# Will this change to a Trainium2 kernel pass its check?

The kernel runs 3 model parts in a row (ditl, santa, persimmon) on the 8 cores of one Trainium2 chip. It is written with Tile and Bass and kept as a source tree under src/, which a build step joins into one file. The check builds it, runs it in the instruction-level simulator with the race detector on, and compares the outputs with a reference. The source before the change passes.

## The change

~~~diff
--- a/src/persimmon/layer.py
+++ b/src/persimmon/layer.py
@@ -46,7 +46,11 @@
     softmax.spread(env, env.persimmon)
     def step(s, t):
         m = env.persimmon
-        values.sums(env, m, s) if t == 0 else values.part(env, m, s, t - 1)
+        if t == 0:
+            values.sums(env, m, s)
+        values.part(env, m, s, t)
+        if t == 2:
+            values.divide(env, m, s)
     return step
 def weigh_rest(env):
     values.finish(env, env.persimmon)
--- a/src/persimmon/values.py
+++ b/src/persimmon/values.py
@@ -1,4 +1,3 @@
-from src.common import warm
 from src.common.section import section
 from src.common.types import ADD, BF16, MUL
 def sums(env, m, s):
@@ -27,29 +26,27 @@
             last = nc.tensor.matmul(o[:, 16 * g : 16 * g + 16], v[:, g % 8, i * 128 : (i + 1) * 128], rhs, start=i == 0, stop=i == 3)
     s.pe.up(last)
     s.free(s.pe, v, m.px, env.arena.psum[1])
+def divide(env, m, s):
+    nc, o = env.nc, env.arena.bank(1)
+    half = lambda i: slice(64 * i, 64 * i + 64)
+    nc.vector.wait_ge(s.pe.sem, s.pe.n)
+    for i in range(2):
+        src = o[half(i), 0:384].rearrange("p (g k n) -> p g k n", k=2, n=8)[:, :, i, :]
+        s.dve.up(nc.vector.tensor_tensor(out=m.u[half(i)].rearrange("p (g n) -> p g n", n=8), in0=src, in1=m.rec[half(i)].rearrange("p (g n) -> p g n", n=8), op=MUL))
+    nc.vector.wait_ge(s.dve.sem, s.dve.n)
+    s.dve.up(nc.vector.tensor_tensor(out=m.u[0:64], in0=m.u[0:64], in1=m.vp[:], op=ADD))
+    s.free(s.dve, m.rec, m.vp, m.u, *env.arena.banks(0))
 def finish(env, m):
     nc, c, a = env.nc, env.consts, env.arena
-    o, out = a.bank(1), a.bank(3)[:, 0:96]
+    out = a.bank(3)[:, 0:96]
     half = lambda i: slice(64 * i, 64 * i + 64)
     with section(env, "c_values", 1) as s:
-        warm.one(env, 2)
-        part(env, m, s, 2)
-        nc.vector.wait_ge(s.pe.sem, s.pe.n)
-        for i in range(2):
-            src = o[half(i), 0:384].rearrange("p (g k n) -> p g k n", k=2, n=8)[:, :, i, :]
-            s.dve.up(nc.vector.tensor_tensor(out=m.u[half(i)].rearrange("p (g n) -> p g n", n=8), in0=src, in1=m.rec[half(i)].rearrange("p (g n) -> p g n", n=8), op=MUL))
-        nc.vector.wait_ge(s.dve.sem, s.dve.n)
-        n = s.dve.up(nc.vector.tensor_tensor(out=m.u[0:64], in0=m.u[0:64], in1=m.vp[:], op=ADD))
-        for _ in range(3):
-            warm.one(env, 2)
-        nc.tensor.wait_ge(s.dve.sem, n)
         for pair in range(2):
             for h in range(2):
                 at = 2 * pair + h
                 last = nc.tensor.matmul(out[half(h), 48 * pair : 48 * pair + 48], c.stack[:], m.u[:, at:192:4], start=True, stop=True)
         nc.scalar.wait_ge(s.pe.sem, s.pe.up(last))
         s.act.up(nc.scalar.copy(m.mix[:].rearrange("p r b -> p (r b)"), out))
-        s.free(s.pe, m.u, c.ones, c.blocks, c.stack, *a.banks(2))
-        s.free(s.dve, m.rec, m.vp, m.u, *a.banks(0))
+        s.free(s.pe, m.u, c.stack)
         s.free(s.act, m.mix, *a.banks(2))
 
--- a/src/santa/layer.py
+++ b/src/santa/layer.py
@@ -142,12 +142,14 @@
         down(env, cc, 1, 0, 2, persimmon.exponents(env))
         add_up(env, cc, 4, 0, 0, 1, sends=0)
         down(env, cc, 2, 0, 3, persimmon.weigh(env))
+        later = []
+        add_up(env, cc, 4, 0, 1, 0, later=later, sends=2)
         persimmon.weigh_rest(env)
         persimmon.mix(env, cc, 3)
-        add_up(env, cc, 4, 0, 1, 0, sends=2)
+        later.pop()()
         add_up(env, cc, 5, 0, 2, 1)
         add_up(env, cc, 6, 0, 3, 0)
-        warm.up(env, 5, 3, 1)
+        warm.up(env, 2, 3, 1)
         persimmon.output(env, cc, 7)
         store(env, 0, 0)
         stream.pause()
~~~

## Review

The change moves the value division into the weigh step and issues an add_up with a later list ahead of weigh_rest. What does the source of src/persimmon/values.py show about the reads, writes, frees and waits before the change?

~~~text
$ cat -n src/persimmon/values.py | sed -n '1,60p'
1	from src.common import warm
2	from src.common.section import section
3	from src.common.types import ADD, BF16, MUL
4	def sums(env, m, s):
5	    nc, c, a = env.nc, env.consts, env.arena
6	    ps, turned = a.bank(0), a.bank(2).bitcast(BF16)[0:64, 0:192]
7	    for h in range(4):
8	        nc.tensor.transpose(turned[:, 48 * h : 48 * h + 48], m.v[:, h, :], c.ident[0:48, 0:48])
9	    for i in range(9):
10	        nc.tensor.matmul(ps[:, 0:192].rearrange("p (g n) -> p g n", n=8), c.ones[:], m.px[:, :, i, :], start=i == 0, stop=i == 8)
11	    last = nc.tensor.matmul(ps[:, 192:384].rearrange("p (g n) -> p g n", n=8), c.ones[:], m.px[:, :, 8, :], start=False, stop=True, skip_group_check=True)
12	    nc.vector.wait_ge(s.pe.sem, s.pe.up(last))
13	    n = s.dve.up(nc.vector.reciprocal(m.rec[:], ps[:, 0:192]))
14	    nc.vector.wait_ge(s.dve.sem, n)
15	    n = s.dve.up(nc.vector.tensor_tensor(out=m.vp[:], in0=ps[0:64, 192:384], in1=m.rec[0:64], op=MUL))
16	    nc.vector.wait_ge(s.dve.sem, n)
17	    by_head = lambda ap: ap.rearrange("p (h b) -> p b h", h=4)
18	    by_pair = lambda ap: ap.rearrange("p (b h) -> p b h", h=4)
19	    s.dve.up(nc.vector.tensor_tensor(out=by_pair(m.vp[:]), in0=by_head(turned), in1=by_pair(m.vp[:]), op=MUL))
20	    s.free(s.pe, m.v, m.px, c.ident, c.ones)
21	    s.free(s.dve, m.rec, m.vp, *a.banks(0, 2))
22	def part(env, m, s, j):
23	    nc, o, v = env.nc, env.arena.bank(1), env.stream.get(f"c_v{j}")
24	    for g in range(8 * j, 8 * j + 8):
25	        for i in range(4):
26	            rhs = m.px[:, g, 2 * i : 2 * i + 2, :].rearrange("p k n -> p (k n)")
27	            last = nc.tensor.matmul(o[:, 16 * g : 16 * g + 16], v[:, g % 8, i * 128 : (i + 1) * 128], rhs, start=i == 0, stop=i == 3)
28	    s.pe.up(last)
29	    s.free(s.pe, v, m.px, env.arena.psum[1])
30	def finish(env, m):
31	    nc, c, a = env.nc, env.consts, env.arena
32	    o, out = a.bank(1), a.bank(3)[:, 0:96]
33	    half = lambda i: slice(64 * i, 64 * i + 64)
34	    with section(env, "c_values", 1) as s:
35	        warm.one(env, 2)
36	        part(env, m, s, 2)
37	        nc.vector.wait_ge(s.pe.sem, s.pe.n)
38	        for i in range(2):
39	            src = o[half(i), 0:384].rearrange("p (g k n) -> p g k n", k=2, n=8)[:, :, i, :]
40	            s.dve.up(nc.vector.tensor_tensor(out=m.u[half(i)].rearrange("p (g n) -> p g n", n=8), in0=src, in1=m.rec[half(i)].rearrange("p (g n) -> p g n", n=8), op=MUL))
41	        nc.vector.wait_ge(s.dve.sem, s.dve.n)
42	        n = s.dve.up(nc.vector.tensor_tensor(out=m.u[0:64], in0=m.u[0:64], in1=m.vp[:], op=ADD))
43	        for _ in range(3):
44	            warm.one(env, 2)
45	        nc.tensor.wait_ge(s.dve.sem, n)
46	        for pair in range(2):
47	            for h in range(2):
48	                at = 2 * pair + h
49	                last = nc.tensor.matmul(out[half(h), 48 * pair : 48 * pair + 48], c.stack[:], m.u[:, at:192:4], start=True, stop=True)
50	        nc.scalar.wait_ge(s.pe.sem, s.pe.up(last))
51	        s.act.up(nc.scalar.copy(m.mix[:].rearrange("p r b -> p (r b)"), out))
52	        s.free(s.pe, m.u, c.ones, c.blocks, c.stack, *a.banks(2))
53	        s.free(s.dve, m.rec, m.vp, m.u, *a.banks(0))
54	        s.free(s.act, m.mix, *a.banks(2))
~~~

The lines show part writing bank 1 and freeing psum[1], the division reading bank 1 and freeing banks(0), and finish making PE wait on the DVE semaphore before its matmuls with c.stack. What do the lines of src/persimmon/layer.py show about weigh, step and weigh_rest?

~~~text
$ cat -n src/persimmon/layer.py | sed -n '1,80p'
1	from src.common import consts, exchange
2	from src.persimmon import keys, ln, out, plan, prepare, proj, scores, softmax, values, weights
3	from src.persimmon import rotate as turns
4	def load(env):
5	    m = env.persimmon = env.arena.table("c", plan.TABLE)
6	    prepare.load(env, m)
7	def coefficients(env):
8	    for t in (env.santa.ya, env.santa.yb, env.persimmon.work):
9	        env.nc.gpsimd.memset(t[:], 1.0)
10	    prepare.coefficients(env, env.persimmon)
11	    consts.ready_pool(env)
12	def turn_keys(env, ns, which):
13	    keys.turn(env, env.persimmon, ns, which)
14	def load_projection(env, i):
15	    weights.projection(env, i)
16	def load_values(env, js):
17	    weights.values(env, js)
18	def load_output(env):
19	    weights.out(env)
20	def level(env):
21	    m = env.santa
22	    return lambda s: ln.level(env, env.persimmon, s, (m.ya, m.yb), m.pairs32)
23	def norm(env):
24	    ln.run(env, env.persimmon)
25	def share(env, cc, slot, slot2):
26	    m, ys = env.persimmon, (env.santa.ya, env.santa.yb)
27	    exchange.from_core_7(env, cc, slot, m.hs[:], lambda r: m.h[:])
28	    exchange.from_core_7(env, cc, slot2, m.xr[:], lambda r: ys[r // 2 % 2][64 * (r // 4) : 64 * (r // 4) + 48, (r % 2) * 256 : (r % 2 + 1) * 256])
29	def project(env):
30	    return lambda s, t: proj.run(env, env.persimmon, s) if t == 0 else None
31	def rotate(env):
32	    turns.run(env, env.persimmon)
33	    out.base(env, env.persimmon)
34	def score(env):
35	    def step(s, t):
36	        if t == 1:
37	            turns.place(env, env.persimmon, s)
38	        for j in ((), (0,), (1, 2))[t]:
39	            scores.part(env, env.persimmon, s, j)
40	    return step
41	def maxima(env):
42	    softmax.maxima(env, env.persimmon)
43	def exponents(env):
44	    return lambda s, t: softmax.exponents(env, env.persimmon, s) if t == 0 else None
45	def weigh(env):
46	    softmax.spread(env, env.persimmon)
47	    def step(s, t):
48	        m = env.persimmon
49	        values.sums(env, m, s) if t == 0 else values.part(env, m, s, t - 1)
50	    return step
51	def weigh_rest(env):
52	    values.finish(env, env.persimmon)
53	def mix(env, cc, slot):
54	    exchange.gather(cc, slot, env.persimmon.mixes[:], env.persimmon.mix[:], "R p k t -> S p R k t")
55	def output(env, cc, slot):
56	    m = env.persimmon
57	    out.run(env, m)
58	    exchange.to_core_0(env, cc, slot, [m.ys[:, r, :] for r in range(8)], m.y[:], m.ys[:])
59	def finish(env):
60	    with exchange.on_core_0(env):
61	        env.nc.sync.dma_start(out=env.outs[2][:, :], in_=env.persimmon.ys[:].rearrange("p r f -> p (r f)"))
~~~

The caller of weigh is still open, and with it the order of the sections. What do these first lines of src/santa/layer.py show about its imports and its table?

~~~text
$ cat -n src/santa/layer.py | sed -n '1,80p'
1	from src.common import exchange, warm
2	from src.common.section import section
3	from src.common.types import ALL
4	from src.ditl import layer as ditl
5	from src.persimmon import layer as persimmon
6	from src.persimmon import weights as persimmon_weights
7	from src.santa import attention, ffn, fold, ln, out, plan, qkv, weights
8	def load(env):
9	    env.santa = env.arena.table("b", plan.TABLE)
10	    env.pack_b = fold.load(env, env.santa)
11	    out.build(env, env.santa)
12	def early(env):
13	    nc, m = env.nc, env.santa
14	    env.pack_b.turn(nc, env.arena.bank(3), env.consts.ident)
15	    fold.bias(env, m)
16	    weights.out(env)
17	    persimmon_weights.keys(env, (1, 2))
18	def give(cc, slot, m, g, i):
19	    nb = out.ORDER[i]
20	    zs = [getattr(m, f"zo{g}{n}")[:] for n in out.ORDER[i - 1 : i + 1]] if i % 2 else None
21	    exchange.scatter(cc, slot + i // 2, getattr(m, f"zo{g}{nb}")[:], getattr(m, f"po{g}{nb}")[:], "R (S i) t f -> S (R i) t f", i=16, wait=i % 2 == 1, acquire=zs)
22	def attention_half(env):
23	    tc, m, x, c = env.tc, env.santa, env.ditl.y, env.consts
24	    landing = [m.xs0[:], m.xs1[:], m.kvs[:]] + [getattr(m, f"zo1{n}")[:] for n in range(4)]
25	    with tc.collective(replica_groups=ALL, shared_outs=landing, sems=5) as cc:
26	        warm.up(env, 2, 7)
27	        ln.first(env, m, x)
28	        exchange.gather(cc, 0, m.xs1[:], m.xt[:, 1], "R p k i -> S p R k i")
29	        env.pack_b.out(env.nc, m.cols[:], "b_q", "b_m")
30	        fold.bias_out(env, m)
31	        qkv.keys_values(env, m)
32	        exchange.gather(cc, 1, m.kvs[:], m.kv[:], "R p k t -> S p R k t")
33	        exchange.gather(cc, 2, m.xs0[:], m.xt[:, 0], "R p k i -> S p R k i")
34	        out.load(env, m)
35	        persimmon.load(env)
36	        env.stream.behind(m.xt, m.kv)
37	        weights.up(env, range(4))
38	        persimmon_weights.keys(env, (0,))
39	        warm.up(env, 24, 3)
40	        qkv.later(env, m)
41	        attention.run(env, m, out.Products(env, m, 1, (1, 3)))
42	        for i in range(4):
43	            give(cc, 3, m, 1, i)
44	    at = {name: env.pack_b.at[name][0] for name in env.pack_b.at}
45	    env.b_up, gains = at["b_up"], (at["g_m"], at["b_m"])
46	    landing = [getattr(m, f"zo0{n}")[:] for n in range(4)] + [m.h2s1[:], m.h2s0[:], env.y0_all[:, :, :]]
47	    with tc.collective(replica_groups=ALL, shared_outs=landing, sems=5) as cc:
48	        rest, one, two = out.Products(env, m, 0, (1, 3, 6, 7)), ln.Second(env, m, 1, c.power3), ln.Second(env, m, 0, c.power4)
49	        out.products(env, rest, 3, 1)
50	        out.sums(env, m, 1, 0, x, 0)
51	        out.products(env, rest, 3, 1)
52	        with section(env, "b_ln2", 0) as s:
53	            out.add(env, m, s, 1, 1, x)
54	            one.spread(s)
55	            turns = iter((2, 2, 2, 0))
56	            one.level(s, lambda: rest.run(s, next(turns), dve=False))
57	            env.nc.tensor.wait_ge(s.dve.sem, s.dve.n)
58	            one.turn(s, gains)
59	        exchange.gather(cc, 2, m.h2s1[:], m.h21[:], "R p k i -> S p R k i")
60	        for i in range(4):
61	            give(cc, 0, m, 0, i)
62	        env.stream.behind(m.h21)
63	        weights.down(env)
64	        persimmon.coefficients(env)
65	        persimmon.turn_keys(env, range(12), 0)
66	        out.add_bias(env, m, 1, 6)
67	        ffn.up(env, m, 1, 0, env.b_up)
68	        env.stream.pause()
69	        ffn.up(env, m, 1, 1, env.b_up)
70	        env.stream.pause()
71	        out.sums(env, m, 0, 0, x, 0)
72	        ditl.finish(env, cc, 4)
73	        with section(env, "b_ln2b", 1) as s:
74	            out.add(env, m, s, 0, 1, x)
75	            two.spread(s)
76	        ffn.up(env, m, 1, 2, env.b_up, two.level)
77	        env.stream.pause()
78	        with section(env, "b_ln2c", 1) as s:
79	            two.turn(s, gains)
80	        exchange.gather(cc, 3, m.h2s0[:], m.h20[:], "R p k i -> S p R k i")
~~~

The persimmon file showed weigh's step calling part with t - 1 before the change. What do the lines of src/santa/layer.py that follow show about add_up and down?

~~~text
$ cat -n src/santa/layer.py | sed -n '81,160p'
81	        ffn.up(env, m, 1, 3, env.b_up)
82	        env.stream.pause()
83	        out.add_bias(env, m, 0, 4)
84	def down(env, cc, slot, g, nb, between=None, then=None):
85	    m = env.santa
86	    part = ffn.down(env, m, g, nb, between)
87	    if then:
88	        then(env)
89	    exchange.scatter(cc, slot, getattr(m, f"z{nb}")[:], part[:], "R (S i) t f -> S (R i) t f", i=16)
90	    env.stream.sent(part)
91	def add_up(env, cc, slot, g, nb, which, b=None, later=None, sends=1):
92	    m, dst, whole = env.santa, env.y1[g][nb], env.y1[g][nb - sends + 1 : nb + 1] if sends > 1 else env.y1[g][nb]
93	    y = ffn.add_up(env, m, g, nb, which, 4 + nb % 2 if b is None else b, env.persimmon.work if g else None)
94	    send = lambda: exchange.to_core_0(env, cc, slot, [dst[r] for r in range(8)], y, whole, sends)
95	    send() if later is None else later.append(send)
96	def store(env, g, nb):
97	    cols = slice(nb * 512, (nb + 1) * 512)
98	    with exchange.on_core_0(env):
99	        env.nc.sync.dma_start(out=env.outs[1][384 * g : 384 * g + 384, cols].rearrange("(r i) f -> r i f", i=48), in_=env.y1[g][nb])
100	def block_1(env):
101	    tc, m, stream = env.tc, env.santa, env.stream
102	    landing = [m.z0[:], m.z1[:], m.z2[:], m.z3[:], env.y1[1][0:2]]
103	    with tc.collective(replica_groups=ALL, shared_outs=landing, sems=6) as cc:
104	        for nb in range(4):
105	            down(env, cc, nb, 1, nb)
106	            ditl.store(env, nb)
107	            if nb:
108	                persimmon.load_projection(env, nb - 1)
109	            if nb > 1:
110	                add_up(env, cc, 2 + nb, 1, nb - 2, nb % 2)
111	def block_0(env):
112	    tc, m, c, stream, later = env.tc, env.santa, env.persimmon, env.stream, []
113	    with tc.collective(replica_groups=ALL, shared_outs=[c.hs[:], c.xr[:], env.y1[1][2:4], m.z0[:]], sems=5) as cc:
114	        ffn.up(env, m, 0, 0, env.b_up)
115	        stream.pause()
116	        ditl.store(env, 4)
117	        ditl.store(env, 5)
118	        add_up(env, cc, 1, 1, 2, 1, 6, later)
119	        ffn.up(env, m, 0, 1, env.b_up)
120	        stream.pause()
121	        persimmon.load_values(env, (0,))
122	        store(env, 1, 0)
123	        add_up(env, cc, 2, 1, 3, 0, 7, later)
124	        ffn.up(env, m, 0, 2, env.b_up, persimmon.level(env))
125	        for send in later:
126	            send()
127	        stream.pause()
128	        store(env, 1, 1)
129	        persimmon.norm(env)
130	        persimmon.share(env, cc, 0, 4)
131	        ffn.up(env, m, 0, 3, env.b_up)
132	        stream.pause()
133	        store(env, 1, 2)
134	        down(env, cc, 3, 0, 0, persimmon.project(env), persimmon.rotate)
135	        store(env, 1, 3)
136	        persimmon.load_values(env, (1, 2))
137	    landing = [m.z1[:], m.z2[:], m.z3[:], c.mixes[:], c.ys[:], env.y1[0][:, :, :, :]]
138	    with tc.collective(replica_groups=ALL, shared_outs=landing, sems=8) as cc:
139	        down(env, cc, 0, 0, 1, persimmon.score(env))
140	        persimmon.load_output(env)
141	        persimmon.maxima(env)
142	        down(env, cc, 1, 0, 2, persimmon.exponents(env))
143	        add_up(env, cc, 4, 0, 0, 1, sends=0)
144	        down(env, cc, 2, 0, 3, persimmon.weigh(env))
145	        persimmon.weigh_rest(env)
146	        persimmon.mix(env, cc, 3)
147	        add_up(env, cc, 4, 0, 1, 0, sends=2)
148	        add_up(env, cc, 5, 0, 2, 1)
149	        add_up(env, cc, 6, 0, 3, 0)
150	        warm.up(env, 5, 3, 1)
151	        persimmon.output(env, cc, 7)
152	        store(env, 0, 0)
153	        stream.pause()
154	        store(env, 0, 1)
155	        store(env, 0, 2)
156	        store(env, 0, 3)
157	        stream.close()
158	        persimmon.finish(env)
~~~

What do section.py's up, free and section do, and which semaphores are given to which section?

~~~text
$ cat -n src/common/section.py | sed -n '1,60p'
1	from contextlib import contextmanager
2	ENGINES = ("pe", "act", "dve", "pool", "sp")
3	class Count:
4	    def __init__(self, sem):
5	        self.sem, self.n = sem, 0
6	    def up(self, inst, by=1):
7	        inst.then_inc(self.sem, by)
8	        self.n += by
9	        return self.n
10	class Section:
11	    def __init__(self, sems, done):
12	        self.done = done
13	        for name, sem in zip(ENGINES, sems):
14	            setattr(self, name, Count(sem))
15	    def free(self, count, *tensors, at=None):
16	        self.done.setdefault((count.sem, count.n if at is None else at), []).extend(t[:] for t in tensors)
17	@contextmanager
18	def section(env, name, which=0):
19	    done = {}
20	    s = Section(env.sems[which], done)
21	    with env.tc.tile_critical(name=name, done=done):
22	        yield s
23	        for e in ENGINES:
24	            c = getattr(s, e)
25	            if c.n:
26	                done.setdefault((c.sem, c.n), [])
~~~

What do the lines of src/santa/ffn.py show about down's step calls, its banks, its waits and its frees, and about add_up?

~~~text
$ cat -n src/santa/ffn.py | sed -n '1,80p'
1	from src.common.groups import Groups
2	from src.common.section import section
3	from src.common.types import ACT, ADD
4	from src.santa import config as cfg
5	def gelu(env, m, s, g, n, bank, bias):
6	    out = getattr(m, f"hid{g}{n // 2}")[:, n % 2, :].rearrange("p (t s i) -> p s t i", t=3, s=8)
7	    return env.nc.scalar.activation(out, bank[:, 0:384].rearrange("p (s t i) -> p s t i", s=8, t=3), ACT.Gelu_apprx_tanh, bias=m.cols[:, bias + n : bias + n + 1])
8	def up(env, m, g, part, bias, between=None):
9	    nc, a, h2s = env.nc, env.arena, (m.h2s0, m.h2s1)[g]
10	    ws = [env.stream.get(f"b_up{j}") for j in range(4)]
11	    with section(env, f"b_up{g}{part}", part % 2) as s:
12	        groups = Groups(env, s, (4, 5))
13	        for n in (2 * part, 2 * part + 1):
14	            def matmuls(bank):
15	                for k in range(cfg.KT):
16	                    last = nc.tensor.matmul(bank[:, 0:384], ws[k // 4][:, k % 4, n * 128 : (n + 1) * 128], h2s[:, :, k, :], start=k == 0, stop=k == cfg.KT - 1)
17	                return last
18	            groups.run(matmuls, (nc.scalar, s.act, lambda bank: [gelu(env, m, s, g, n, bank, bias)]))
19	            s.free(s.act, a.psum[4 + n % 2])
20	            if between and n % 2 == 0:
21	                between(s)
22	        if g == 0 and part == 3:
23	            nc.scalar.preload_act_table(ACT.Exp)
24	        env.stream.go(nc.tensor)
25	        s.free(s.pe, h2s, *ws)
26	        s.free(s.act, getattr(m, f"hid{g}{part}"), m.cols)
27	def down(env, m, g, nb, between=None):
28	    nc, a, hids = env.nc, env.arena, [getattr(m, f"hid{g}{i}") for i in range(4)]
29	    part = getattr(m, f"part{g}{nb % (4, 3)[g]}")
30	    ws = [env.stream.get(f"b_down{j}") for j in range(4)]
31	    with section(env, f"b_down{g}{nb}", nb % 2) as s:
32	        groups = Groups(env, s, (6, 7) if nb % 2 == 0 else (7, 6))
33	        for t in range(3):
34	            def matmuls(bank):
35	                for k in range(cfg.HID):
36	                    last = nc.tensor.matmul(bank, hids[k // 2][:, k % 2, t * 128 : (t + 1) * 128], ws[k // 2][:, k % 2, nb * 512 : (nb + 1) * 512], start=k == 0, stop=k == cfg.HID - 1)
37	                return last
38	            groups.run(matmuls, (nc.scalar, s.act, lambda bank: [nc.scalar.copy(part[:, t, :], bank)]))
39	            if between:
40	                between(s, t)
41	            s.free(s.act, a.psum[groups.banks[t % 2]])
42	        env.stream.go(nc.tensor)
43	        s.free(s.pe, *hids, *ws)
44	        s.free(s.act, part)
45	    return part
46	def add_up(env, m, g, nb, which, b, stats=None):
47	    nc, a, fold, rows = env.nc, env.arena, env.consts.fold, slice(64 * (nb // 2), 64 * (nb // 2) + 48)
48	    z, ps, cols = getattr(m, f"z{nb}"), env.arena.bank(b), slice(nb % 2 * 512, nb % 2 * 512 + 512)
49	    y, x1 = (m.ya, m.yb)[nb % 2], (m.x10, m.x11)[g]
50	    with section(env, f"b_sum{g}{nb}", which) as s:
51	        for t in range(3):
52	            last = nc.tensor.matmul(ps[rows], fold[:, t, :], z[:, t, :], start=t == 0, stop=t == 2)
53	        if g == 0 and nb == 3:
54	            env.stream.go(nc.tensor)
55	        nc.vector.wait_ge(s.pe.sem, s.pe.up(last))
56	        n = s.dve.up(nc.vector.tensor_tensor(out=y[rows], in0=ps[rows], in1=x1[rows, cols], op=ADD))
57	        s.free(s.dve, *a.banks(b))
58	        if stats is not None:
59	            nc.vector.wait_ge(s.dve.sem, n)
60	            s.dve.up(nc.vector.bn_stats(out=stats[rows, 6 * (nb % 2) : 6 * (nb % 2) + 6], in_=y[rows]))
61	            s.free(s.dve, stats)
62	        s.free(s.pe, z, fold)
63	        s.free(s.dve, y, x1)
64	    return y[rows]
~~~

What do the lines of src/common/exchange.py show about the order, acquires and waits of the send helpers gather, scatter and to_core_0?

~~~text
$ cat -n src/common/exchange.py | sed -n '1,70p'
1	from contextlib import contextmanager
2	from concourse import mybir
3	from concourse.replica_groups import get_cc_xor_peer_info
4	from src.common.types import CORES
5	class Due:
6	    total = {}
7	def _land(cc, slot, inc, wait, acquire, sources=()):
8	    key = (id(cc), slot)
9	    Due.total[key] = Due.total.get(key, 0) + inc
10	    if wait:
11	        cc.wait_inc(cc.sems[slot], Due.total.pop(key), acquire=acquire if isinstance(acquire, list) else [acquire], acquire_for_writing=list(sources))
12	def gather(cc, slot, dst, src, pattern, wait=True, acquire=None):
13	    inc = cc.remote_dma_broadcast_einops(dst, src, remote_sem=cc.sems[slot], repeat=pattern)
14	    _land(cc, slot, inc, wait, dst if acquire is None else acquire)
15	def scatter(cc, slot, dst, src, pattern, wait=True, acquire=None, **sizes):
16	    inc = cc.remote_dma_broadcast_einops(dst, src, remote_sem=cc.sems[slot], rearrange=pattern, sizes=sizes or None)
17	    _land(cc, slot, inc, wait, dst if acquire is None else acquire)
18	def to_core_0(env, cc, slot, dst, src, whole, sends=1):
19	    for arm in env.tc.SwitchCoreId([mybir.EngineType.Pool], n=128):
20	        rank = arm.logical % CORES
21	        peers = [get_cc_xor_peer_info(arm.logical - rank + r, r, node_id_4=arm.node_id_4) for r in range(CORES)]
22	        to = peers[rank]
23	        cc.remote_dma(dst[rank], src, remote_sem=cc.sems[slot], pid=to.peer_pid, routing_id=to.peer_routing_id, dma_engine_mask=to.peer_dma_mask)
24	        if rank == 0 and sends:
25	            cc.wait_inc(cc.sems[slot], sends * sum(p.peer_dma_mask.bit_count() for p in peers), acquire=[whole])
26	def from_core_7(env, cc, slot, dst, src):
27	    for arm in env.tc.SwitchCoreId([mybir.EngineType.Pool], n=128):
28	        rank = arm.logical % CORES
29	        peers = [get_cc_xor_peer_info(arm.logical - rank + 7, 7 ^ r, node_id_4=arm.node_id_4) for r in range(CORES)]
30	        for r, to in enumerate(peers if rank == 7 else ()):
31	            cc.remote_dma(dst, src(r), remote_sem=cc.sems[slot], pid=to.peer_pid, routing_id=to.peer_routing_id, dma_engine_mask=to.peer_dma_mask)
32	        cc.wait_inc(cc.sems[slot], peers[rank].peer_dma_mask.bit_count(), acquire=[dst])
33	@contextmanager
34	def on_core_0(env):
35	    with env.tc.If(env.pid == 0):
36	        yield
~~~

Hazards to settle: m.u now written inside b_down03, possibly over live bytes; PE's dropped wait on DVE; section semaphore sets after reordering b_sum01; part(2) needing c_v2 earlier; bank 1. Where does the persimmon plan set the addresses?

~~~text
$ grep -rnE 'KB|"u"|TABLE|"y[ab]"|"px"' src/persimmon/plan.py
1:from src.common.types import BF16, F32, KB
2:A = 4 * KB
3:T = A + 196 * KB
4:TABLE = {
5:    "xn": ([128, 1024], BF16, A + 34 * KB),
6:    "h": ([128, 16, 48], BF16, A + 38 * KB),
7:    "hs": ([128, 16, 48], BF16, A + 40 * KB),
10:    "qd": ([48, 4, 2, 64], BF16, A + 3 * KB),
11:    "v": ([48, 4, 64], BF16, A + 39 * KB + 512),
12:    "rot": ([48, 2, 4, 64], F32, A + 26 * KB),
13:    "t2": ([48, 2, 4, 64], F32, A + 10 * KB),
14:    "sel": ([128, 192, 8], F32, A + 40 * KB),
15:    "px": ([128, 24, 9, 8], BF16, A + 46 * KB),
16:    "rec": ([128, 192], F32, A + 50 * KB),
17:    "u": ([128, 192], BF16, A + 51 * KB),
18:    "vp": ([64, 192], F32, A + 34 * KB),
19:    "mixes": ([128, 8, 2, 48], BF16, A + 36 * KB + 512),
20:    "ys": ([48, 8, 256], BF16, A + 20 * KB),
29:    "e9": ([128, 24, 9], F32, A + 34 * KB + 768),
30:    "small": ([128, 4, 32], F32, A + 35 * KB + 608),
31:    "mix": ([128, 2, 48], BF16, A + 9 * KB + 256),
32:    "gb": ([128, 2, 16], BF16, A + 9 * KB + 448),
33:    "gains": ([48, 2, 64], BF16, A + 9 * KB + 512),
34:    "angle": ([48, 2, 16], BF16, A + 9 * KB + 768),
36:    "sf": ([48, 2, 32], F32, A + 8 * KB + 512),
37:    "work": ([128, 32], F32, A + 8 * KB + 768),
39:    "ss": ([48, 24], F32, A + 9 * KB),
~~~

At which offsets do the santa tiles, among them z1, ya, yb, hid0, part0 and x10, lie?

~~~text
$ cat -n src/santa/plan.py | sed -n '1,80p'
1	from src.common.types import BF16, F32, KB
2	A = 4 * KB
3	T = A + 196 * KB
4	SLOTS = [A + (100 + 8 * i) * KB for i in range(12)]
5	TABLE = {
6	    "wf": ([128, 8, 512], BF16, A + 44 * KB),
7	    "ga": ([128, 2, 2, 8], BF16, A + 58 * KB + 512),
8	    "ga32": ([128, 2, 2, 8], F32, A + 58 * KB + 576),
9	    "fold": ([128, 2, 256], F32, A + 59 * KB),
10	    "rows": ([44, 128], BF16, A + 43 * KB),
11	    "cols": ([128, 44], F32, T + 6688),
12	    "bias": ([128, 4], F32, T + 6880),
13	    "work": ([128, 64], F32, A + 8 * KB),
14	    "brow": ([128, 1024], BF16, A),
15	    "xn": ([128, 1024], BF16, A + 6 * KB),
16	    "xt": ([128, 2, 8, 48], BF16, A + 40 * KB),
17	    "xs0": ([128, 8, 8, 48], BF16, A + 12 * KB),
18	    "xs1": ([128, 8, 8, 48], BF16, A + 18 * KB),
19	    "kv": ([128, 2, 96], BF16, A + 42 * KB),
20	    "kvs": ([128, 8, 2, 96], BF16, A + 64 * KB),
21	    "q": ([128, 2, 768], BF16, A + 28 * KB),
22	    "kt": ([128, 768], BF16, A + 31 * KB),
23	    "vt": ([128, 768], BF16, A + 32 * KB + 512),
24	    "v": ([128, 6, 128], BF16, A + 34 * KB),
25	    "p": ([128, 3, 768], BF16, A + 18 * KB),
26	    "pt": ([128, 2, 768], BF16, A + 24 * KB),
27	    "mixq": ([128, 2, 128], BF16, A + 52 * KB),
28	    "nm": ([128, 12], F32, A + 52 * KB + 512),
29	    "sums": ([128, 12], F32, A + 52 * KB + 576),
30	    "rec": ([128, 12], F32, A + 52 * KB + 640),
31	    "mix0": ([128, 2, 384], BF16, A + 3 * KB + 512),
32	    "mix1": ([128, 2, 384], BF16, A + 2 * KB),
33	    "pairs32": ([128, 128], F32, A + 27 * KB),
34	    "pairs16": ([128, 128], BF16, A + 27 * KB + 512),
35	    **{f"po1{i}": ([128, 3, 512], BF16, SLOTS[5 + i // 2] + i % 2 * 3 * KB) for i in range(4)},
36	    **{f"po0{i}": ([128, 3, 512], BF16, A + (18, 21, 28, 31)[i] * KB) for i in range(4)},
37	    **{f"zo{g}{i}": ([128, 3, 512], BF16, SLOTS[8 + 2 * g + i // 2] + i % 2 * 3 * KB) for g in range(2) for i in range(4)},
38	    "x11": ([128, 1024], F32, A + 12 * KB),
39	    "x10": ([128, 1024], F32, A + 16 * KB),
40	    "xn21": ([128, 1024], BF16, A + 36 * KB),
41	    "xn20": ([128, 1024], BF16, A + 2 * KB),
42	    "h21": ([128, 16, 48], BF16, A + 24 * KB),
43	    "h20": ([128, 16, 48], BF16, A + 25 * KB + 512),
44	    "h2s1": ([128, 8, 16, 48], BF16, A + 40 * KB),
45	    "h2s0": ([128, 8, 16, 48], BF16, A + 52 * KB),
46	    **{f"hid{g}{i}": ([128, 2, 384], BF16, A + (28 + 6 * g) * KB + 1536 * i) for g in range(2) for i in range(4)},
47	    **{f"part1{i}": ([128, 3, 512], BF16, (A + 20 * KB, SLOTS[11], SLOTS[11] + 3 * KB)[i]) for i in range(3)},
48	    **{f"part0{i}": ([128, 3, 512], BF16, A + (52 + 3 * i) * KB) for i in range(4)},
49	    **{f"z{i}": ([128, 3, 512], BF16, A + (64 + 3 * i) * KB) for i in range(4)},
50	    "ya": ([128, 512], BF16, A + 5 * KB),
51	    "yb": ([128, 512], BF16, A + 6 * KB),
52	}
~~~

Addresses come from the plans; the section semaphore hazard stays open. Where in docs is the done argument of tile_critical described?

~~~text
$ grep -rnE 'done=|`done|tile_critical' docs
(library or docs, not printed)
~~~

The grep pointed to docs/trainium-docs/programming-models/02-tile.md lines 118 to 160 for the section rules. What do those lines say about the waits, the counts and shared semaphores?

~~~text
$ cat -n docs/trainium-docs/programming-models/02-tile.md | sed -n '116,172p'
(library or docs, not printed)
~~~

For a section with done=, Tile holds each instruction inside the body behind the prior work on the tensors which that instruction uses (02-tile.md). Accesses to tensors that alloc_sbuf_tensor_at placed on shared bytes under different names are ordered as if they overlapped in one tensor, except among the instructions of one body; a body's own increment of a listed semaphore is held back until the section before has finished its count on it. u spans A + 51 KB to 384 bytes above it; part03 starts at A + 61 KB, rec ends 768 bytes above A + 50 KB. No hazard was found to fire.

## Verdict

1. values.part(2) and the division move from c_values into b_down03, and b_sum01 is written before c_values while its send stays behind mix in the source.
2. Bank 1: c_values waited for PE before the division. Now divide follows part(2) at t == 2 and waits for s.pe.n, which part raised (values.py line 28). All 24 groups of 16 columns, 384 in all, are then written.
3. rec and vp: sums waits after the first two DVE steps; divide waits for s.dve.n before it reads vp, which covers the last write of vp and both halves of u.
4. u: the PE wait on DVE is gone, but u is listed under DVE's final count in b_down03, so Tile makes the c_values matmuls wait (02-tile.md, section rules). Within b_down03, u's bytes meet neither px, rec, vp, hid0 nor part03.
5. Frees: ones and blocks are no longer used in c_values; u, stack, mix and banks(2) are still listed.
6. Semaphores: counts start at section entry, and a body's own increment of a listed semaphore is held back until the section before has finished its count on it. b_sum01 uses set 0, b_down03 and c_values use set 1.
7. Deadlock: b_sum01 needs z1, awaited in slot 0 before. In the source, mix still stands before the slot 4 send of b_sum01. c_v2 is loaded before this collective.
8. The weightiest risk, u crossing sections, is closed by step 4.

Forecast: passes.

## The check

~~~text
tile_stack_ditl_santa_persimmon.py: 50 modules, 2002 lines
Relative error of output 0 in the simulator: 2.409e-03
Relative error of output 1 in the simulator: 4.862e-03
Relative error of output 2 in the simulator: 5.115e-03
1 passed
~~~

## What the pass rests on

The run agreed: 1 passed, with relative errors of 2.409e-03, 4.862e-03 and 5.115e-03. The safety of the move rests in part on divide's DVE wait for the PE count that part(2) raises, since Tile does not order the instructions of one body against each other. Does the race detector report the read of bank 1 once that wait is taken out?

The wait of DVE for s.pe.n in divide orders the read of bank 1 behind the last matmul of part(2), now in the same b_down03 section, where Tile does not order the two against each other. The earlier PE wait of DVE in the section, in sums, covers a count raised before part(0), so without this line nothing orders the first two multiplications with the matmuls of parts 0 to 2. The kernel should fail with a data race on the pair0 PSUM tensor between PE writes and DVE reads. Its bytes were likely written through pair0 before, so no unwritten read should be reported first.

~~~diff
--- a/src/persimmon/values.py
+++ b/src/persimmon/values.py
@@ -29,7 +29,6 @@
 def divide(env, m, s):
     nc, o = env.nc, env.arena.bank(1)
     half = lambda i: slice(64 * i, 64 * i + 64)
-    nc.vector.wait_ge(s.pe.sem, s.pe.n)
     for i in range(2):
         src = o[half(i), 0:384].rearrange("p (g k n) -> p g k n", k=2, n=8)[:, :, i, :]
         s.dve.up(nc.vector.tensor_tensor(out=m.u[half(i)].rearrange("p (g n) -> p g n", n=8), in0=src, in1=m.rec[half(i)].rearrange("p (g n) -> p g n", n=8), op=MUL))
~~~

The build should succeed, and the simulator should stop on pair0, with a DVE tensor_tensor from divide in src/persimmon/values.py and a PE matmul from part as the two accesses.

~~~text
tile_stack_ditl_santa_persimmon.py: 50 modules, 2001 lines
E   concourse.bass_interp.WorkerRaceCondition: Worker process crashed during simulation: 1 (exit code 1), 2 (exit code 1), 3 (exit code 1), 4 (exit code 1), 5 (exit code 1), 6 (exit code 1), 7 (exit code 1), 8 (exit code 1)
E   Worker 1 raised bass_rust.PsumBankConflict: PSUM bank conflict (core 0): DVE READ(pair0) and the earlier PE WRITE(pair0) both use PSUM bank 1, partitions 0-31, and nothing orders them: the earlier instruction is PE instruction #2117 and engine DVE is only synchronized with PE instructions through #2067. Two engines may not access one 2048-byte PSUM bank within the same 32-partition quadrant at the same time, reads included and whether or not their bytes overlap (here partitions 0-127 on PE and 0-63 on DVE): the bank is one single-ported RAM per partition and the hardware does not arbitrate. On trn2 the NEFF runs to completion and NRT reports TRAINIUM_NC_ERROR_TYPE_PSUM_COLLISION (NRT_EXEC_COMPLETED_WITH_ERR, code 1004), a colliding read can return corrupted data and a colliding Activation or DVE write is mostly dropped; measured for every pairing of a PE write, an Activation read or write and a DVE read or write in one block, clean across quadrants and across banks. Order the two with a semaphore wait, or put them on different banks. (neuron-cc's scheduler fences such pairs, in a
E   Prior Instruction I-5757 :  PE Matmult out=[dt.float32@pair0_set+672:[[1024, 128], [1, 16]]] in=[dt.bfloat16@timed_kernel/c_px_2120_set+736:[[1728, 128], [1, 16]], dt.bfloat16@timed_kernel/w_c_v1_5282_set+1152:[[4096, 128], [1, 128]]] start_tensor_calc=False stop_tensor_calc=False tile_size=(128, 128) tile_position=(0, 0)  layer=timed_kernel
E   Current Instruction I-5823 : DVE TensorTensor out=[dt.bfloat16@timed_kernel/c_u_2122_set:[[192, 64], [1, 192]]] in=[dt.float32@pair0_set+512:[[1024, 64], [16, 24], [1, 8]], dt.float32@timed_kernel/c_rec_2121_set:[[192, 64], [1, 192]]] op=AluOpType.mult  update:S[dve1]++1 layer=timed_kernel
E   Prior WRITE AP: PhysicalAccessPattern(ap=[[1024, 128], [1, 16]], offset=672, dtype=dt.float32, dynamic_ap_info=None, memref='pair0', memsetref='pair0_set', shape_register=None, bass_ap=None)
E   Current READ AP: PhysicalAccessPattern(ap=[[1024, 64], [16, 24], [1, 8]], offset=512, dtype=dt.float32, dynamic_ap_info=None, memref='pair0', memsetref='pair0_set', shape_register=None, bass_ap=None)
E   Prior Instruction Traceback:
E     File "test_sim_stack_ditl_santa_persimmon.py", line 1161, in test_tile_stack_ditl_santa_persimmon
E       _rtest()
E     File "test_sim_stack_ditl_santa_persimmon.py", line 867, in test_tile_stack_ditl_santa_persimmon
E       _ret = tile_stack_ditl_santa_persimmon_kernel(tc, ins, outs)
E     File "src/main.py:24, in tile_stack_ditl_santa_persimmon_kernel
E       schedule__run(env)
E     File "src/schedule.py:10, in schedule__run
E       santa_layer__block_0(env)
E     File "src/santa/layer.py:144, in santa_layer__block_0
E       santa_layer__down(env, cc, 2, 0, 3, persimmon_layer__weigh(env))
E     File "src/santa/layer.py:86, in santa_layer__down
E       part = santa_ffn__down(env, m, g, nb, between)
E     File "src/santa/ffn.py:40, in santa_ffn__down
E       between(s, t)
E     File "src/persimmon/layer.py:51, in step
E       persimmon_values__part(env, m, s, t)
E     File "src/persimmon/values.py:26, in persimmon_values__part
E       last = nc.tensor.matmul(o[:, 16 * g : 16 * g + 16], v[:, g % 8, i * 128 : (i + 1) * 128], rhs, start=i == 0, stop=i == 3)
E   Current Instruction Traceback:
E     File "test_sim_stack_ditl_santa_persimmon.py", line 1161, in test_tile_stack_ditl_santa_persimmon
E       _rtest()
E     File "test_sim_stack_ditl_santa_persimmon.py", line 867, in test_tile_stack_ditl_santa_persimmon
E       _ret = tile_stack_ditl_santa_persimmon_kernel(tc, ins, outs)
E     File "src/main.py:24, in tile_stack_ditl_santa_persimmon_kernel
E       schedule__run(env)
E     File "src/schedule.py:10, in schedule__run
E       santa_layer__block_0(env)
E     File "src/santa/layer.py:144, in santa_layer__block_0
E       santa_layer__down(env, cc, 2, 0, 3, persimmon_layer__weigh(env))
E     File "src/santa/layer.py:86, in santa_layer__down
E       part = santa_ffn__down(env, m, g, nb, between)
E     File "src/santa/ffn.py:40, in santa_ffn__down
E       between(s, t)
...
E       persimmon_values__divide(env, m, s)
E     File "src/persimmon/values.py:34, in persimmon_values__divide
E       s.dve.up(nc.vector.tensor_tensor(out=m.u[half(i)].rearrange("p (g n) -> p g n", n=8), in0=src, in1=m.rec[half(i)].rearrange("p (g n) -> p g n", n=8), op=common_types__MUL))
E   (The other workers' errors are in this exception's `raised`, and on stderr.)
1 failed
~~~

## Why

In src/persimmon/values.py, divide makes DVE wait for s.pe.n, the count that part(2) has just raised in b_down03, before it reads bank 1 of pair0. The changed kernel passed with that wait. With only that line removed, all eight workers crashed, and worker 1 raised PsumBankConflict: DVE was synchronized with PE through #2067, while the conflicting matmul of part, reading c_v1, was #2117. The runs do not isolate the hand-over of u to c_values or the earlier b_sum01.

In these runs, DVE's division of bank 1 held, in c_values before the change and in b_down03 after it, behind a wait for the PE count of part(2), and it failed in b_down03 without that wait.

Read before the verdict: src/persimmon/values.py:1-60, src/persimmon/layer.py:1-80, src/santa/layer.py:1-80, src/santa/layer.py:81-160, src/common/section.py:1-60, src/santa/ffn.py:1-80, src/common/exchange.py:1-70, src/santa/plan.py:1-80, docs/trainium-docs/programming-models/02-tile.md:116-172.
